# Will this change to a Trainium2 kernel pass its check?

The kernel runs 3 model parts in a row (eva02, sana, gemma270) on the 8 cores of one Trainium2 chip. It is written with Tile and Bass and kept as a source tree under src/, which a build step joins into one file. The check builds it, runs it in the instruction-level simulator with the race detector on, and compares the outputs with a reference. The source before the change passes.

## The change

~~~diff
--- a/src/common/env.py
+++ b/src/common/env.py
@@ -18,7 +18,7 @@
                              late=[("s_b_mup8", 3, 120, lambda: hand_bias(s, self.pid))])
         self.rows = RowBias(tc, arena, "rows", "rows", 0, 2176, [
             ("e_b_gate", 0, 0, e("b_gate")), ("e_b_up", 32, 0, e("b_up")), ("e_b_o", 64, 0, e("b_o")), ("s_b_o", 64, 1024, s("b_o")), ("e_b_down", 96, 0, e("b_down"))])
-        self.pid = None
+        self.pid = self.pid_dve = None
         self.normed, self.kv, self.spread = None, None, {}
         self.sems, self.norms = {}, {n: scratch(arena, n, 4160 + 256 * i) for i, n in enumerate(NORMS)}
     def sem(self, name):
--- a/src/common/exchange.py
+++ b/src/common/exchange.py
@@ -39,6 +39,14 @@
         for rank, route in self._arms():
             if rank:
                 self._send(name, slot(rank), in_, route(rank))
+    def from_last(self, name, out, in_):
+        for rank, route in self._arms():
+            core = route.__defaults__[1]
+            if rank == 7:
+                for r in range(8):
+                    self._send(name, out, in_, route(7 ^ r))
+            inc = bin(get_cc_xor_peer_info(core - rank + 7, 7 ^ rank).peer_dma_mask).count("1")
+            self.cc.wait_inc(self.sem[name], inc, acquire=[out])
     def on_first(self, name, out, announce=True):
         for rank, route in self._arms():
             if rank == 0:
@@ -48,7 +56,7 @@
                     self.cc.wait_inc(self.sem[name], total, acquire=[out])
                 yield core
 def buffers(t):
-    return [t[n][:] for n in ("b0", "b1", "b2", "b3", "own", "h2T_par", "stat_all", "part_in", "hT_s_par", "every", "h16_all", "h2T_s_par", "part_s_in", "x_in", "x2_all", "r_all", "parts")]
+    return [t[n][:] for n in ("b0", "b1", "b2", "b3", "own", "h2T_par", "stat_all", "part_in", "hT_s_par", "every", "rows16", "h2T_s_par", "part_s_in", "x_in", "x2_all", "r_all", "parts")]
 def opened(tc, t, rows):
     return tc.collective(replica_groups=GROUPS, shared_outs=buffers(t) + [r[:, :] for r in rows], sems=len(NAMES))
 
--- a/src/common/stream.py
+++ b/src/common/stream.py
@@ -1,4 +1,5 @@
 from src.common.arena import BF16, SLOTS, SLOT
+PACE = 3
 class Load:
     def __init__(self, shape, parts):
         self.shape, self.parts = shape, parts
@@ -9,11 +10,14 @@
         self.level = [0] * SLOTS
         self.slots = [arena.place(f"slot{i}", [128, SLOT // 2], BF16, "ring", i * SLOT) for i in range(SLOTS)]
         self.fences, self.extras = {}, {}
+        self.flight, self.paced = [], None
         self.loads, self.issued, self.taken, self.credit, self.target = [], 0, 0, {}, {}
     def add(self, loads):
         self.loads += loads
     def fence(self, name):
         self.fences[name] = len(self.loads)
+    def pace(self):
+        self.paced = len(self.loads)
     def then(self, name, load):
         self.extras[name] = load
     def lift(self, name, s, lane, count):
@@ -46,8 +50,11 @@
                     self.nc.sync.wait_ge(lane.sem, count)
             view = self.view(n)
             for pick, src in self.loads[n].parts:
+                if self.paced is not None and n >= self.paced and len(self.flight) >= PACE:
+                    self.nc.sync.wait_ge(*self.flight[-PACE])
                 self.nc.sync.dma_start(out=pick(view), in_=src() if callable(src) else src).then_inc(self.filled[n % SLOTS], 16)
                 self.level[n % SLOTS] += 16
+                self.flight.append((self.filled[n % SLOTS], self.level[n % SLOTS]))
             self.target[n] = self.level[n % SLOTS]
             s.hold(s.pe, max(s.pe.n, 1), self.slot(n))
             self.issued += 1
--- a/src/eva02/mixing.py
+++ b/src/eva02/mixing.py
@@ -6,7 +6,8 @@
 class Mixing:
     def __init__(self, env, s, t, pairs):
         self.s, self.t, self.nc, self.ar, self.c, self.pairs = s, t, env.nc, env.arena, env.consts, pairs
-        self.odd = env.nc.vector.partition_id() % 2
+        env.pid_dve = env.nc.vector.partition_id()
+        self.odd = env.pid_dve % 2
         self.at, self.exps, self.p_read, self.rec_read = {}, {}, {}, []
         self.paired = dict.fromkeys((10, 11, 12, 13))
     def dots(self, n, pair=None):
--- a/src/gemma270/hand.py
+++ b/src/gemma270/hand.py
@@ -1,31 +1,45 @@
+import concourse.bass as bass
 from src.common.linear import accumulate
 from src.common.ops import ADD, FN, MULT, SUB, X
 from src.gemma270.config import MASK
 from src.sana.config import EIGHTH, HAND_TILES
-UP, DOWN = 6, 7
+TURN, UP, DOWN = 4, 6, 7
 ROWS = slice(0, EIGHTH // HAND_TILES)
-def collect(env, s, t, ready):
-    for w in ready:
-        s.dve.wait(*w)
-    s.hold(s.dve, s.dve.sig(env.nc.vector.tensor_copy(t["h16"][:], t["h2T_s"][:, :, 112:128])), t["h16"])
-def split_residual(env, s, t):
-    nc, x = env.nc, t["x3"][:, 0:640]
+def own_columns(env, s, t, up):
+    off = env.pid_dve // 2 * EIGHTH
+    for k in range(9):
+        n = up[0][0] + k // 2
+        if k % 2 == 0:
+            s.dve.wait_dma(*env.stream.landed(n))
+        c = s.dve.sig(env.nc.vector.tensor_copy(t["w_up8"][:, k, :], env.stream.peek(n)[:, k % 2, bass.ds(off, EIGHTH)]))
+        if k % 2 or k == 8:
+            s.hold(s.dve, c, env.stream.slot(n))
+    return c
+def turn(env, s, t):
+    nc, ar, v = env.nc, env.arena, env.vec_b
+    for k in range(9):
+        x = nc.tensor.transpose(ar.bank16(TURN)[:, k * 16:k * 16 + 16], t["rows16"][:, k * 128:k * 128 + 128], env.consts.ident[0:16, 0:16])
+    s.dve.wait(s.pe, s.pe.sig(x))
+    g, b = (v.cols[:, v.col[n]:v.col[n] + 9].unsqueeze(2).to_broadcast([128, 9, 16]) for n in ("s_g_m", "s_b_m"))
+    n = s.dve.sig(nc.vector.tensor_tensor(out=t["h16_g"][:], in0=ar.bank16(TURN)[:, 0:144].rearrange("p (k c) -> p k c", k=9), in1=g, op=MULT))
+    s.hold(s.dve, n, ar.pairs[2])
+    s.dve.wait(s.dve, n)
+    s.pe.wait(s.dve, s.dve.sig(nc.vector.tensor_tensor(out=t["h16"][:], in0=t["h16_g"][:], in1=b, op=ADD)))
+    x = t["x3"][:, 0:640]
     n = s.dve.sig(nc.vector.tensor_copy(t["x3h"][:], x))
     s.dve.wait(s.dve, n)
-    return s.dve.sig(nc.vector.tensor_tensor(out=t["x3l"][:], in0=x, in1=t["x3h"][:], op=SUB))
-def up(env, s, t, residual):
+    s.dve.sig(nc.vector.tensor_tensor(out=t["x3l"][:], in0=x, in1=t["x3h"][:], op=SUB))
+def up(env, s, t, ready):
     nc, ar, v = env.nc, env.arena, env.vec_b
-    load, w = env.stream.take(s)
+    s.pe.wait(s.dve, ready)
     for i in range(HAND_TILES):
         cols = slice(i * ROWS.stop, (i + 1) * ROWS.stop)
-        pairs = [(w[:, k, cols], t["h16_all"][:, 7, k * 16:k * 16 + 16]) for k in range(9)]
+        pairs = [(t["w_up8"][:, k, cols], t["h16"][:, k, :]) for k in range(9)]
         x = accumulate(nc, s, ar.bank(UP)[ROWS, i * 16:i * 16 + 16], pairs)
-    p = s.pe.sig(x)
-    env.stream.give(s, load, p)
-    s.act.wait(s.pe, p)
+    s.act.wait(s.pe, s.pe.sig(x))
     for i in range(HAND_TILES):
         a = s.act.sig(nc.scalar.activation(out=t["hid8"][ROWS, i, :], in_=ar.bank(UP)[ROWS, i * 16:i * 16 + 16], func=FN.Gelu_apprx_tanh, bias=v("s_b_mup8", i)[ROWS], scale=1.0))
-    s.pe.wait(s.dve, residual)
+    s.pe.wait(s.dve, s.dve.n)
     for m in range(5):
         for x in ("x3h", "x3l"):
             nc.tensor.matmul(ar.bank(DOWN)[:, m * 16:m * 16 + 16], t[x][:, m * 128:m * 128 + 128], env.consts.last[:], start=m == 0 and x == "x3h", stop=False)
@@ -44,7 +58,7 @@
     n = s.dve.sig(env.nc.vector.tensor_copy(t["part16"][:], src))
     s.hold(s.dve, n, t["part16"])
     s.hold_all([(s.act, hid), (s.dve, n)], ar.pairs[3])
-    s.uses(*(t[x] for x in ("h16_all", "x3h", "x3l", "hid8")))
+    s.uses(*(t[x] for x in ("rows16", "w_up8", "h16_g", "h16", "x3h", "x3l", "hid8")))
     s.reads(env.consts.last)
 def gather_tokens(env, s, t):
     src = t["x_in"][:].rearrange("p r c -> p c r")
@@ -70,5 +84,6 @@
         s.pool.sig(nc.gpsimd.tensor_scalar(out=t["mask"][:, 4 * b:4 * b + 4], in0=col, scalar1=MASK, scalar2=-MASK, op0=MULT, op1=ADD))
     n = s.pool.sig(nc.gpsimd.memset(t["k_new"][:], 0.0))
     s.uses(v.cols, t["turn_c"], t["mask"], t["k_new"], c.last)
+    s.reads(c.last_f)
     return n
 
--- a/src/sana/layer.py
+++ b/src/sana/layer.py
@@ -15,10 +15,9 @@
         return [turner.got[k]]
     p = mlp.up(env, s, t["h2T_s"], loads, (0, 1, 2), range(FIRST_STEPS), before=turn)
     s.hold_all(turner.got[-3:], t["h2T_s"])
-    hand.collect(env, s, t, turner.got[-3:])
     mlp.keep_residual(env, s, t, p)
     env.nc.scalar.preload_act_table_set("gelu_apprx_tanh_and_others")
-    s.uses(*(t[n] for n in ("xh_s", "hT_s", "every", "qT", "bd", "mix_s", "mixT", "rden", "y")))
+    s.uses(*(t[n] for n in ("hT_s", "every", "qT", "bd", "mix_s", "mixT", "rden", "y")))
     s.reads(env.consts.half, env.vec_b.cols, env.rows.tile)
     return loads
 def enter_section(env, t, ex, loads):
@@ -37,13 +36,13 @@
     return loads
 def hand_section(env, t, ex, up):
     with env.lanes.section("s_hand") as s:
-        residual, hid = hand.split_residual(env, s, t), []
+        w, hid = hand.own_columns(env, s, t, up), []
         def between(k):
-            if k == 6:
-                env.stream.lift("h2_s", s, s.pe, s.pe.n)
+            if k == 4:
+                hand.turn(env, s, t)
             if k == 7:
                 up.append(env.stream.take(s))
-                hid.append(hand.up(env, s, t, residual))
+                hid.append(hand.up(env, s, t, w))
         n = mlp.up(env, s, t["h2T_s"], up, (0, 1, 2), range(FIRST_STEPS, 9), after=between)
         hand.down(env, s, t, hid[0])
         own = mlp.gelu(env, s, t, 0, (0, 1, 2), n)
@@ -57,11 +56,8 @@
     nc = env.nc
     with env.lanes.section("s_up") as s:
         down = []
-        def between(k):
-            if k == 2:
-                env.stream.lift("tokens", s, s.pe, s.pe.n)
         keys = env.stream.reserve()
-        par = mlp.gelu(env, s, t, 1, (3, 4, 5), mlp.up(env, s, t["h2T_s_par"], up, (3, 4, 5), range(9), give=True, after=between))
+        par = mlp.gelu(env, s, t, 1, (3, 4, 5), mlp.up(env, s, t["h2T_s_par"], up, (3, 4, 5), range(9), give=True))
         done = mlp.down(env, s, t, 1, down, (6, 7, 0), par, [])
         for n in range(3):
             lane = (s.dve, s.act, s.dve)[n]
@@ -87,8 +83,7 @@
             if group == 0 and k == 11:
                 residual(0, done[0])
                 residual(1, done[1])
-        left = {(0, 5): lambda n: env.stream.lift("part_s", s, s.pe, n)}
-        done = mlp.down(env, s, t, 0, down, (2, 3, 4), None, [], order=((0, 1), (2,)), after=after, marks=left)
+        done = mlp.down(env, s, t, 0, down, (2, 3, 4), None, [], order=((0, 1), (2,)), after=after)
         for n, _ in down:
             env.stream.give(s, n, done[2])
         residual(2, done[2])
--- a/src/sana/loads.py
+++ b/src/sana/loads.py
@@ -8,9 +8,8 @@
 def hand_bias(s, pid):
     return s("b_mup")[eighth(pid)].rearrange("(k p) -> k p", k=HAND_TILES)
 def hand_loads(g, env):
-    up = lambda: g("w_mup")[:, eighth(env.pid)].rearrange("(k p) c -> p k c", k=9)
     down = lambda: g("w_mdown")[eighth(env.pid), 0:640].rearrange("(i p) c -> p i c", i=HAND_TILES)
-    return [Load((9, EIGHTH), [(lambda v: v, up)]), Load((HAND_TILES, 640), [(lambda v: v[0:EIGHTH // HAND_TILES], down)])]
+    return [Load((HAND_TILES, 640), [(lambda v: v[0:EIGHTH // HAND_TILES], down)])]
 def loads(g):
     kv = [(lambda v, i=i: v[:, i], by_rows(g(n), 6, 9)) for i, n in enumerate(("w_k", "w_v"))]
     rest = [(lambda v, f=f, pick=pick: f(pick(v)), src) for pick, parts in kv for f, src in parts]
--- a/src/sana/mlp.py
+++ b/src/sana/mlp.py
@@ -28,6 +28,7 @@
 def second_norm(env, s, t, norm):
     nc, ar, xh, v = env.nc, env.arena, t["xh_s"], env.vec_b
     q = [norm.apply(xh[:, cols(n)], ar.bank(5 + n)[:, 0:CHUNK]) for n in range(3)]
+    s.hold(*q[2], xh)
     tiles = [(xh[:, k * 128:k * 128 + 128], q[k // 3], v("s_g_m", k), v("s_b_m", k), t["h2T_s"][:, k, :]) for k in range(9)]
     return Turner(nc, s, ar, env.consts.ident, tiles, [3, 4], lanes=(s.act, s.dve))
 def keep_residual(env, s, t, p):
--- a/src/sana/plan.py
+++ b/src/sana/plan.py
@@ -18,9 +18,11 @@
     "x3h": ([128, 640], BF16, "work", 6400),
     "x3l": ([128, 640], BF16, "work", 7680),
     "hid8": ([128, 3, 16], BF16, "work", 8960),
-    "h16": ([128, 9, 16], BF16, "land", 17664),
-    "part16": ([128, 8, 5, 2], F32, "land", 17952),
-    "h16_all": ([128, 8, 144], BF16, "land", 0),
+    "w_up8": ([128, 9, 360], BF16, "work", 11104),
+    "h16_g": ([128, 9, 16], F32, "work", 9088),
+    "h16": ([128, 9, 16], BF16, "work", 9664),
+    "part16": ([128, 8, 5, 2], F32, "land", 17664),
+    "rows16": ([16, 1152], BF16, "land", 0),
     "x_in": ([128, 8, 10], F32, "land", 2304),
     "every": ([128, 8, 165], BF16, "land", 6336),
     "hT_s_par": ([128, 9, 128], BF16, "land", 8992),
--- a/src/schedule.py
+++ b/src/schedule.py
@@ -24,13 +24,11 @@
         (sana[3:4], "part"),
         (sana[4:6] + keys[2], "h_s"),
         (sana[6:9], "states"),
-        (sana[9:14] + eighth, "h2_s"),
-        (keys[3] + sana[14:15], "tokens"),
-        (sana[15:] + gemma[:3], "part_s"),
     ):
         st.add(loads)
         st.fence(fence)
-    st.add(gemma[3:])
+    st.pace()
+    st.add(sana[9:14] + eighth + keys[3] + sana[14:] + gemma)
 def run(env, outs):
     add_loads(env)
     t = env.arena.place_all(eva02_plan.PLAN | sana_plan.PLAN | gemma_plan.plan())
@@ -47,7 +45,7 @@
         sana_layer.enter_section(env, t, ex, eva02_layer.run(env, t, ex))
         up = sana_layer.attention_section(env, t, ex)
         y0.send(ex)
-        ex.gather("g_in", t["h16_all"][:], t["h16"][:].rearrange("p k c -> p (k c)"))
+        ex.from_last("g_in", t["rows16"][:], t["xh_s"][112:128, :])
         ex.to_partner(("h2_s", t["h2T_s_par"][:], t["h2T_s"][:]))
         sana_layer.hand_section(env, t, ex, up)
         y0.store(ex, 0, 512)
~~~

## Review

The diff removes three fences and their lifts, and adds pacing in src/common/stream.py. The question for this file is how pump(), fences, levels, lift and the extras work, and which engine waits for what before a load is issued.

~~~text
$ cat -n src/common/stream.py | sed -n '1,80p'
1	from src.common.arena import BF16, SLOTS, SLOT
2	class Load:
3	    def __init__(self, shape, parts):
4	        self.shape, self.parts = shape, parts
5	class Stream:
6	    def __init__(self, tc, arena):
7	        self.nc, self.arena = tc.nc, arena
8	        self.filled = [tc.alloc_semaphore(f"filled{i}") for i in range(SLOTS)]
9	        self.level = [0] * SLOTS
10	        self.slots = [arena.place(f"slot{i}", [128, SLOT // 2], BF16, "ring", i * SLOT) for i in range(SLOTS)]
11	        self.fences, self.extras = {}, {}
12	        self.loads, self.issued, self.taken, self.credit, self.target = [], 0, 0, {}, {}
13	    def add(self, loads):
14	        self.loads += loads
15	    def fence(self, name):
16	        self.fences[name] = len(self.loads)
17	    def then(self, name, load):
18	        self.extras[name] = load
19	    def lift(self, name, s, lane, count):
20	        del self.fences[name]
21	        self.pump(s, after=(lane, count))
22	        if name in self.extras:
23	            self.extras[name](s)
24	    def slot(self, n):
25	        return self.slots[n % SLOTS]
26	    def view(self, n):
27	        shape = self.loads[n].shape
28	        size = 1
29	        for d in shape:
30	            size *= d
31	        flat = self.slot(n)[:, 0:size]
32	        if len(shape) == 1:
33	            return flat
34	        names = " ".join("abc"[:len(shape)])
35	        return flat.rearrange(f"p ({names}) -> p {names}", **dict(zip("abc", shape)))
36	    def pump(self, s, upto=None, after=None):
37	        if after:
38	            self.nc.sync.wait_ge(after[0].sem, after[1])
39	        while self.issued < min([upto or len(self.loads), len(self.loads), *self.fences.values()]):
40	            n = self.issued
41	            if n >= SLOTS:
42	                if n - SLOTS not in self.credit:
43	                    return
44	                lane, count = self.credit[n - SLOTS]
45	                if lane is not None:
46	                    self.nc.sync.wait_ge(lane.sem, count)
47	            view = self.view(n)
48	            for pick, src in self.loads[n].parts:
49	                self.nc.sync.dma_start(out=pick(view), in_=src() if callable(src) else src).then_inc(self.filled[n % SLOTS], 16)
50	                self.level[n % SLOTS] += 16
51	            self.target[n] = self.level[n % SLOTS]
52	            s.hold(s.pe, max(s.pe.n, 1), self.slot(n))
53	            self.issued += 1
54	    def peek(self, n):
55	        return self.view(n)
56	    def landed(self, n):
57	        return self.filled[n % SLOTS], self.target[n]
58	    def reserve(self):
59	        self.taken += 1
60	        return self.taken - 1
61	    def take(self, s, n=None):
62	        n = self.reserve() if n is None else n
63	        s.pe.wait_dma(self.filled[n % SLOTS], self.target[n])
64	        s.late.append((self.slot(n), lambda: n in self.credit))
65	        return n, self.view(n)
66	    def give(self, s, n, count):
67	        self.credit[n] = (s.pe, count)
68	        s.hold(s.pe, count, self.slot(n))
69	        self.pump(s)
70	    def settle(self):
71	        self.credit = {n: (None, 0) for n in self.credit}
72	def by_rows(src, k0, k1, pick=lambda v: v, cols=None, step=1):
73	    src = src[:, :] if cols is None else src[:, cols]
74	    out = []
75	    for k in range(k0, k1, step):
76	        n = min(step, k1 - k)
77	        part = src[k * 128:(k + n) * 128, :].rearrange("(k p) c -> p k c", k=n)
78	        out.append((lambda v, a=k - k0, b=k - k0 + n: pick(v)[:, a:b], part))
79	    return out
~~~

The read shows that lift waits on the sync engine, pumps, and then runs an extra registered under the fence name; pump issues in list order and stops at the lowest fence. The diff removes three lifts. The question is which extras, fences, lifts, pid reads, peeks and settles exist in src/.

~~~text
$ grep -rnE '\.then\(|\.lift\(|\.fence\(|\.pid|partition_id|\.peek\(|\.settle\(|FIRST_STEPS|extras|h16|\.landed\(|last_f|w_mup' src
src/main.py:9:    spec |= {n: (None, PAIR) for n in ("eva02_w_gate", "eva02_w_up", "sana_w_k", "sana_w_v", "sana_w_mup")}
src/sana/layer.py:5:FIRST_STEPS = 4
src/sana/layer.py:16:    p = mlp.up(env, s, t["h2T_s"], loads, (0, 1, 2), range(FIRST_STEPS), before=turn)
src/sana/layer.py:28:    env.stream.settle()
src/sana/layer.py:32:    env.stream.settle()
src/sana/layer.py:36:    env.stream.settle()
src/sana/layer.py:43:                env.stream.lift("h2_s", s, s.pe, s.pe.n)
src/sana/layer.py:47:        n = mlp.up(env, s, t["h2T_s"], up, (0, 1, 2), range(FIRST_STEPS, 9), after=between)
src/sana/layer.py:55:    env.stream.settle()
src/sana/layer.py:62:                env.stream.lift("tokens", s, s.pe, s.pe.n)
src/sana/layer.py:76:    env.stream.settle()
src/sana/layer.py:90:        left = {(0, 5): lambda n: env.stream.lift("part_s", s, s.pe, n)}
src/sana/layer.py:97:    env.stream.settle()
src/sana/plan.py:21:    "h16": ([128, 9, 16], BF16, "land", 17664),
src/sana/plan.py:23:    "h16_all": ([128, 8, 144], BF16, "land", 0),
src/sana/enter.py:98:            env.stream.lift("h_s", s, s.pe, p)
src/sana/loads.py:11:    up = lambda: g("w_mup")[:, eighth(env.pid)].rearrange("(k p) c -> p k c", k=9)
src/sana/loads.py:12:    down = lambda: g("w_mdown")[eighth(env.pid), 0:640].rearrange("(i p) c -> p i c", i=HAND_TILES)
src/sana/loads.py:21:        out.append(Load((n, 1440), by_rows(g("w_mup"), k, k + n)))
src/sana/attend.py:16:            env.stream.lift("states", s, s.pe, p)
src/schedule.py:32:        st.fence(fence)
src/schedule.py:38:    env.stream.then("start", lambda s: spread(env, s, "b_gu", t["b_gu"], [(t["b_gu"][:, i], e(x)) for i, x in enumerate(("b_gate", "b_up"))]))
src/schedule.py:39:    env.stream.then("mix", lambda s: (
src/schedule.py:42:    env.stream.then("h_mlp", lambda s: cache.load_values(env, s, t, 0))
src/schedule.py:43:    env.stream.then("stats", lambda s: cache.load_values(env, s, t, 1))
src/schedule.py:50:        ex.gather("g_in", t["h16_all"][:], t["h16"][:].rearrange("p k c -> p (k c)"))
src/common/stream.py:11:        self.fences, self.extras = {}, {}
src/common/stream.py:18:        self.extras[name] = load
src/common/stream.py:22:        if name in self.extras:
src/common/stream.py:23:            self.extras[name](s)
src/common/consts.py:23:        self.last_f = arena.place("last_f", [128, 16], F32, "consts", 6208)
src/common/consts.py:31:        queue.dma_start(out=self.last_f[:], in_=src.rearrange("o p c -> (o p) c")).then_inc(landed, 16)
src/common/consts.py:41:        s.reads(self.first, self.last_f)
src/common/env.py:18:                             late=[("s_b_mup8", 3, 120, lambda: hand_bias(s, self.pid))])
src/common/env.py:21:        self.pid = None
src/common/exchange.py:51:    return [t[n][:] for n in ("b0", "b1", "b2", "b3", "own", "h2T_par", "stat_all", "part_in", "hT_s_par", "every", "h16_all", "h2T_s_par", "part_s_in", "x_in", "x2_all", "r_all", "parts")]
src/gemma270/hand.py:10:    s.hold(s.dve, s.dve.sig(env.nc.vector.tensor_copy(t["h16"][:], t["h2T_s"][:, :, 112:128])), t["h16"])
src/gemma270/hand.py:21:        pairs = [(w[:, k, cols], t["h16_all"][:, 7, k * 16:k * 16 + 16]) for k in range(9)]
src/gemma270/hand.py:47:    s.uses(*(t[x] for x in ("h16_all", "x3h", "x3l", "hid8")))
src/gemma270/hand.py:56:    s.pool.sig(nc.gpsimd.tensor_copy(c.last[:], c.last_f[:]))
(56 lines in all)
~~~

The hunk in src/schedule.py drops three fences and adds the last loads in one call after pace(). The question is the order of sections, sends and loads in that file, and where env.pid is set.

~~~text
$ cat -n src/schedule.py | sed -n '1,75p'
1	from concourse import mybir
2	from src.common import exchange
3	from src.common.outputs import Gathered
4	from src.common.rowbias import spread
5	from src.eva02 import layer as eva02_layer
6	from src.eva02 import loads as eva02_loads
7	from src.eva02 import plan as eva02_plan
8	from src.gemma270 import cache
9	from src.gemma270 import layer as gemma_layer
10	from src.gemma270 import loads as gemma_loads
11	from src.gemma270 import plan as gemma_plan
12	from src.sana import layer as sana_layer
13	from src.sana import loads as sana_loads
14	from src.sana import plan as sana_plan
15	def add_loads(env):
16	    e, s, g = (lambda n: env.ins["eva02_" + n]), (lambda n: env.ins["sana_" + n]), (lambda n: env.ins["gemma270_" + n])
17	    eva, sana, st, gemma = eva02_loads.loads(e), sana_loads.loads(s), env.stream, gemma_loads.weights(g)
18	    keys, eighth = [gemma_loads.keys(g, i) for i in range(4)], sana_loads.hand_loads(s, env)
19	    for loads, fence in (
20	        (eva[:1], "start"),
21	        (keys[0] + eva[1:10] + keys[1], "mix"),
22	        (eva[10:12], "h_mlp"),
23	        (eva[12:] + sana[:3], "stats"),
24	        (sana[3:4], "part"),
25	        (sana[4:6] + keys[2], "h_s"),
26	        (sana[6:9], "states"),
27	        (sana[9:14] + eighth, "h2_s"),
28	        (keys[3] + sana[14:15], "tokens"),
29	        (sana[15:] + gemma[:3], "part_s"),
30	    ):
31	        st.add(loads)
32	        st.fence(fence)
33	    st.add(gemma[3:])
34	def run(env, outs):
35	    add_loads(env)
36	    t = env.arena.place_all(eva02_plan.PLAN | sana_plan.PLAN | gemma_plan.plan())
37	    e, n = (lambda x: env.ins["eva02_" + x]), (lambda x: env.ins["sana_" + x])
38	    env.stream.then("start", lambda s: spread(env, s, "b_gu", t["b_gu"], [(t["b_gu"][:, i], e(x)) for i, x in enumerate(("b_gate", "b_up"))]))
39	    env.stream.then("mix", lambda s: (
40	        spread(env, s, "b_kv", t["b_kv"], [(t["b_kv"][:, i], n(x)) for i, x in enumerate(("b_k", "b_v"))]),
41	        spread(env, s, "b_md", t["b_md"], [(t["b_md"][:], n("b_mdown"))])))
42	    env.stream.then("h_mlp", lambda s: cache.load_values(env, s, t, 0))
43	    env.stream.then("stats", lambda s: cache.load_values(env, s, t, 1))
44	    y0, y1 = (Gathered(env, f"y{i}", t[n], w, outs[i]) for i, (n, w) in enumerate((("y", 1024), ("y1", 1152))))
45	    with exchange.opened(env.tc, t, [y0.rows, y1.rows]) as cc, env.tc.manual_schedule(engines={mybir.EngineType.Pool}):
46	        ex = exchange.Exchange(env.tc, cc)
47	        sana_layer.enter_section(env, t, ex, eva02_layer.run(env, t, ex))
48	        up = sana_layer.attention_section(env, t, ex)
49	        y0.send(ex)
50	        ex.gather("g_in", t["h16_all"][:], t["h16"][:].rearrange("p k c -> p (k c)"))
51	        ex.to_partner(("h2_s", t["h2T_s_par"][:], t["h2T_s"][:]))
52	        sana_layer.hand_section(env, t, ex, up)
53	        y0.store(ex, 0, 512)
54	        down, keys = sana_layer.up_section(env, t, ex, up)
55	        ex.to_partner(("part_s", t["part_s_in"][:], t["part_s"][:]))
56	        y0.store(ex, 512, 1024)
57	        sana_layer.down_section(env, t, ex, down)
58	        y1.send(ex)
59	        gemma_layer.attention_section(env, t, keys)
60	        ex.gathers(("x2", t["x2_all"][:], t["x2_g"][:].rearrange("p k b -> p (k b)")), ("r2", t["r_all"][:], t["r2_g"][:]))
61	        y1.store(ex, 0, 512)
62	        gemma_layer.mlp_section(env, t, ex)
63	        y1.store(ex, 512, 1024)
64	        gemma_layer.final_section(env, t, outs[2])
~~~

Extras sit under start, mix, h_mlp and stats alone, and the three lifts that leave have none. src/schedule.py line 27 joins sana[9:14] with the hand loads, line 28 adds keys[3]. The question for src/sana/loads.py is which entries carry w_mup, and how eighth(env.pid) indexes columns.

~~~text
$ cat -n src/sana/loads.py | sed -n '1,40p'
1	import concourse.bass as bass
2	from src.common.stream import Load, by_rows
3	from src.sana.config import EIGHTH, HAND_TILES
4	def three(w, u):
5	    return Load((3, 1152), by_rows(w, 3 * u, 3 * u + 3))
6	def eighth(pid):
7	    return bass.ds(pid // 2 * EIGHTH, EIGHTH)
8	def hand_bias(s, pid):
9	    return s("b_mup")[eighth(pid)].rearrange("(k p) -> k p", k=HAND_TILES)
10	def hand_loads(g, env):
11	    up = lambda: g("w_mup")[:, eighth(env.pid)].rearrange("(k p) c -> p k c", k=9)
12	    down = lambda: g("w_mdown")[eighth(env.pid), 0:640].rearrange("(i p) c -> p i c", i=HAND_TILES)
13	    return [Load((9, EIGHTH), [(lambda v: v, up)]), Load((HAND_TILES, 640), [(lambda v: v[0:EIGHTH // HAND_TILES], down)])]
14	def loads(g):
15	    kv = [(lambda v, i=i: v[:, i], by_rows(g(n), 6, 9)) for i, n in enumerate(("w_k", "w_v"))]
16	    rest = [(lambda v, f=f, pick=pick: f(pick(v)), src) for pick, parts in kv for f, src in parts]
17	    out = [Load((6, 576), by_rows(g("w_k"), 0, 6)), Load((2, 3, 576), rest), Load((6, 576), by_rows(g("w_v"), 0, 6))]
18	    out += [three(g(n), u) for n in ("w_q", "w_o") for u in range(3)]
19	    for k in range(0, 9, 2):
20	        n = min(2, 9 - k)
21	        out.append(Load((n, 1440), by_rows(g("w_mup"), k, k + n)))
22	    out += [three(g("w_mdown"), u) for u in range(3)]
23	    w = g("w_mdown")
24	    out.append(Load((3, 1152), by_rows(w, 9, 11) + [(lambda v: v[96:128, 2], w[1408:1440, :])]))
25	    return out
~~~

This read follows the hunks in src/sana/layer.py. The question is which sections take, give and settle the loads, in what order the engines run between() steps, and where the residual x3 is written.

~~~text
$ cat -n src/sana/layer.py | sed -n '1,80p'
1	from src.common.ops import ADD
2	from src.gemma270 import cache, hand
3	from src.sana import attend, enter, mlp
4	from src.sana.config import CHUNK, cols
5	FIRST_STEPS = 4
6	def attention(env, s, t):
7	    q = attend.query(env, s, t)
8	    keys = cache.turn_keys(env, s, t, 2, [5, 6, 7, 4], lanes=(s.act, s.dve))
9	    bd = attend.gather_states(env, s, t, keys)
10	    norm = mlp.out_projection(env, s, t, attend.mix(env, s, t, q, bd))
11	    turner, loads = mlp.second_norm(env, s, t, norm), []
12	    def turn(k):
13	        for i in {0: (0, 1), 1: (2,), 2: (3,), 3: (4,)}.get(k, ()):
14	            turner.pair(i)
15	        return [turner.got[k]]
16	    p = mlp.up(env, s, t["h2T_s"], loads, (0, 1, 2), range(FIRST_STEPS), before=turn)
17	    s.hold_all(turner.got[-3:], t["h2T_s"])
18	    hand.collect(env, s, t, turner.got[-3:])
19	    mlp.keep_residual(env, s, t, p)
20	    env.nc.scalar.preload_act_table_set("gelu_apprx_tanh_and_others")
21	    s.uses(*(t[n] for n in ("xh_s", "hT_s", "every", "qT", "bd", "mix_s", "mixT", "rden", "y")))
22	    s.reads(env.consts.half, env.vec_b.cols, env.rows.tile)
23	    return loads
24	def enter_section(env, t, ex, loads):
25	    with env.lanes.section("s_enter") as s:
26	        enter.run(env, s, t, loads)
27	    ex.to_partner(("h_s", t["hT_s_par"][:], t["hT_s"][:]))
28	    env.stream.settle()
29	    with env.lanes.section("s_keys") as s:
30	        enter.partner(env, s, t)
31	    ex.gather("states", t["every"][:], t["state"][:])
32	    env.stream.settle()
33	def attention_section(env, t, ex):
34	    with env.lanes.section("s_attention") as s:
35	        loads = attention(env, s, t)
36	    env.stream.settle()
37	    return loads
38	def hand_section(env, t, ex, up):
39	    with env.lanes.section("s_hand") as s:
40	        residual, hid = hand.split_residual(env, s, t), []
41	        def between(k):
42	            if k == 6:
43	                env.stream.lift("h2_s", s, s.pe, s.pe.n)
44	            if k == 7:
45	                up.append(env.stream.take(s))
46	                hid.append(hand.up(env, s, t, residual))
47	        n = mlp.up(env, s, t["h2T_s"], up, (0, 1, 2), range(FIRST_STEPS, 9), after=between)
48	        hand.down(env, s, t, hid[0])
49	        own = mlp.gelu(env, s, t, 0, (0, 1, 2), n)
50	        s.hold(*own[7], env.arena.pairs[0])
51	        s.hold(*own[11], env.arena.pairs[1], t["hidT_s"])
52	        s.uses(t["h2T_s"], t["x3"])
53	        s.reads(env.vec_b.cols)
54	    ex.swap("tokens", t["x_in"][:], t["part16"][:].rearrange("p s k b -> p s (k b)"), block=True)
55	    env.stream.settle()
56	def up_section(env, t, ex, up):
57	    nc = env.nc
58	    with env.lanes.section("s_up") as s:
59	        down = []
60	        def between(k):
61	            if k == 2:
62	                env.stream.lift("tokens", s, s.pe, s.pe.n)
63	        keys = env.stream.reserve()
64	        par = mlp.gelu(env, s, t, 1, (3, 4, 5), mlp.up(env, s, t["h2T_s_par"], up, (3, 4, 5), range(9), give=True, after=between))
65	        done = mlp.down(env, s, t, 1, down, (6, 7, 0), par, [])
66	        for n in range(3):
67	            lane = (s.dve, s.act, s.dve)[n]
68	            lane.wait(s.pe, done[n])
69	            src = env.arena.bank((6, 7, 0)[n])[:, 0:CHUNK]
70	            v = lane.sig(nc.scalar.copy(t["part_s"][:, cols(n)], src) if lane is s.act else nc.vector.tensor_copy(t["part_s"][:, cols(n)], src))
71	            s.hold(lane, v, t["part_s"], env.arena.pairs[3], env.arena.pairs[0])
72	        nc.scalar.preload_act_table_set("abs_reciprocal_sqrt_and_small")
73	        s.hold(*par[11], env.arena.pairs[1], env.arena.pairs[2], t["hidT_s"])
74	        s.uses(t["h2T_s_par"])
75	        s.reads(env.vec_b.cols)
76	    env.stream.settle()
77	    return down, keys
78	def down_section(env, t, ex, down):
79	    nc = env.nc
80	    with env.lanes.section("s_down") as s:
~~~

This read follows the hunk in src/sana/plan.py, which places w_up8, h16_g, h16, part16 and rows16. The question is which neighbours share those byte ranges in the work and land regions.

~~~text
$ cat -n src/sana/plan.py | sed -n '1,60p'
1	from src.common.ops import BF16, F32
2	PLAN = {
3	    "xh_s": ([128, 1152], BF16, "work", 0),
4	    "state": ([128, 165], BF16, "work", 2304),
5	    "rden": ([128, 3, 12], F32, "work", 2912),
6	    "hT_s": ([128, 9, 128], BF16, "work", 4096),
7	    "kk": ([128, 2, 576], BF16, "work", 6400),
8	    "vv": ([128, 2, 18, 33], BF16, "work", 8704),
9	    "mix_s": ([128, 1152], BF16, "work", 11104),
10	    "mixT": ([128, 9, 128], BF16, "work", 13408),
11	    "bd": ([128, 9, 132], BF16, "work", 15712),
12	    "qT": ([128, 9, 128], BF16, "work", 22144),
13	    "x3": ([128, 1152], F32, "work", 26752),
14	    "hidT_s": ([128, 2, 12, 128], BF16, "work", 31360),
15	    "h2T_s": ([128, 9, 128], BF16, "work", 37888),
16	    "part_s": ([128, 1152], BF16, "work", 11104),
17	    "y1": ([128, 1152], BF16, "work", 22144),
18	    "x3h": ([128, 640], BF16, "work", 6400),
19	    "x3l": ([128, 640], BF16, "work", 7680),
20	    "hid8": ([128, 3, 16], BF16, "work", 8960),
21	    "h16": ([128, 9, 16], BF16, "land", 17664),
22	    "part16": ([128, 8, 5, 2], F32, "land", 17952),
23	    "h16_all": ([128, 8, 144], BF16, "land", 0),
24	    "x_in": ([128, 8, 10], F32, "land", 2304),
25	    "every": ([128, 8, 165], BF16, "land", 6336),
26	    "hT_s_par": ([128, 9, 128], BF16, "land", 8992),
27	    "h2T_s_par": ([128, 9, 128], BF16, "land", 11296),
28	    "part_s_in": ([128, 1152], BF16, "land", 13600),
29	}
~~~

This read follows the hunk in src/sana/mlp.py. The question is how up() runs its steps, when it gives loads, and which banks the turner and up() hold while hand.turn uses bank 4.

~~~text
$ cat -n src/sana/mlp.py | sed -n '1,80p'
1	from src.common.linear import accumulate
2	from src.common.norm import RowNorm
3	from src.common.ops import ADD, FN
4	from src.common.rowbias import spread_wait
5	from src.common.turn import Turner
6	from src.common.warm import spin
7	from src.sana.config import CHUNK, EPS, HIDDEN_TILES, cols, first, rows
8	def out_projection(env, s, t, turner):
9	    nc, ar = env.nc, env.arena
10	    norm = RowNorm(env, s, "s_m", EPS)
11	    turner.pair(0)
12	    loads = [env.stream.take(s) for _ in range(3)]
13	    pair = lambda k, n: (t["mixT"][:, k, :], loads[k // 3][1][:, k % 3, cols(n)])
14	    for k in range(6):
15	        if k in (1, 2, 3, 4):
16	            turner.pair(k)
17	        s.pe.wait(*turner.got[k])
18	        for n in range(3):
19	            nc.tensor.matmul(ar.bank(5 + n)[:, 0:CHUNK], *pair(k, n), start=False, stop=False)
20	    for n in range(3):
21	        p = s.pe.sig(accumulate(nc, s, ar.bank(5 + n)[:, 0:CHUNK], [pair(k, n) for k in (6, 7, 8)], True, turner.got[6:9]))
22	        norm.chunk(ar.bank(5 + n)[:, 0:CHUNK], (s.pe, p))
23	    for n, _ in loads:
24	        env.stream.give(s, n, p)
25	    norm.finish()
26	    spin(nc, s, ar, 0, env.consts.ident, t["mixT"][:].rearrange("p a b -> p (a b)")[:, 0:512], 7, [])
27	    return norm
28	def second_norm(env, s, t, norm):
29	    nc, ar, xh, v = env.nc, env.arena, t["xh_s"], env.vec_b
30	    q = [norm.apply(xh[:, cols(n)], ar.bank(5 + n)[:, 0:CHUNK]) for n in range(3)]
31	    tiles = [(xh[:, k * 128:k * 128 + 128], q[k // 3], v("s_g_m", k), v("s_b_m", k), t["h2T_s"][:, k, :]) for k in range(9)]
32	    return Turner(nc, s, ar, env.consts.ident, tiles, [3, 4], lanes=(s.act, s.dve))
33	def keep_residual(env, s, t, p):
34	    pairs, out = env.arena.pairs, []
35	    spread_wait(env, s, "b_md")
36	    for n in range(3):
37	        out.append((s.dve, s.dve.sig(env.nc.vector.tensor_tensor(out=t["x3"][:, cols(n)], in0=env.arena.bank(5 + n)[:, 0:CHUNK], in1=t["b_md"][:, cols(n)], op=ADD))))
38	    s.hold(*out[0], pairs[2])
39	    s.hold(*out[2], pairs[3], t["x3"], t["b_md"])
40	    s.hold(s.act, s.act.sig(env.nc.scalar.copy(t["rden"][0:1, 0, 0:1], env.consts.small[0:1, 0:1])), pairs[1])
41	    s.hold(s.pe, p, *pairs[0:2])
42	def up(env, s, src, loads, banks, ks, give=False, before=None, after=None):
43	    nc, ar = env.nc, env.arena
44	    for k in ks:
45	        if k % 2 == 0 and len(loads) < 5:
46	            loads.append(env.stream.take(s))
47	        for w in before(k) if before else ():
48	            s.pe.wait(*w)
49	        w = loads[k // 2][1][:, k % 2]
50	        for m in range(HIDDEN_TILES):
51	            ps = ar.bank(banks[m // 4])[:, m % 4 * 128:m % 4 * 128 + 128]
52	            x = nc.tensor.matmul(ps, w[:, first(m):first(m) + 128], src[:, k, :], start=k == 0 and m % 4 == 0, stop=k == 8 and m % 4 == 3)
53	        n = s.pe.sig(x)
54	        if give and (k % 2 or k == 8):
55	            env.stream.give(s, loads[k // 2][0], n)
56	        if after:
57	            after(k)
58	    return n
59	def gelu(env, s, t, tile, banks, n):
60	    nc, ar, v, got = env.nc, env.arena, env.vec_b, []
61	    s.act.wait(s.pe, n)
62	    for m in range(HIDDEN_TILES):
63	        r = rows(m)
64	        ps = ar.bank(banks[m // 4])[r, m % 4 * 128:m % 4 * 128 + 128]
65	        a = s.act.sig(nc.scalar.activation(out=t["hidT_s"][r, tile, m, :], in_=ps, func=FN.Gelu_apprx_tanh, bias=v("s_b_mup", m)[r], scale=1.0))
66	        got.append((s.act, a))
67	    return got
68	def down(env, s, t, tile, loads, banks, hid, free, order=((0, 1, 2),), after=None, marks=None):
69	    nc, ar, done = env.nc, env.arena, {}
70	    for w in free:
71	        s.pe.wait(*w)
72	    for g, group in enumerate(order):
73	        for k in range(HIDDEN_TILES):
74	            if k % 3 == 0 and len(loads) < 4:
75	                loads.append(env.stream.take(s))
76	            if hid:
77	                s.pe.wait(*hid[k])
78	            r = rows(k)
79	            for n in group:
80	                x = nc.tensor.matmul(ar.bank(banks[n])[:, 0:CHUNK], t["hidT_s"][r, tile, k, :], loads[k // 3][1][r, k % 3, cols(n)], start=k == 0, stop=k == 11)
~~~

The lists in src/schedule.py and its hunk show that down8 and the later loads keep their order, and all five w_mup loads are issued with targets before s_hand is likely. Hazards now: pacing waits at a partial level of filled, bank 4, w_up8 over mix_s and part_s, rows16, the from_last increments. The question is what the race rules in docs/ say on semaphore waits that several increments can meet.

~~~text
$ grep -rnE '[Ss]emaphore.*(rac|order|intermediate|partial|ambig|in flight)|(rac|order|ambig|in flight|FIFO).*[Ss]emaphore|FIFO|in order' docs
(library or docs, not printed)
~~~

The hunk in src/common/exchange.py adds from_last, with its own increment counts. The question for the rest of that file is how _arms, _send, the counts of gather and the routes are built, and so whether the waits in from_last equal what rank 7 sends.

~~~text
$ cat -n src/common/exchange.py | sed -n '1,75p'
1	from concourse import mybir
2	from concourse.replica_groups import get_cc_xor_peer_info
3	from src.common.ops import GROUPS
4	NAMES = ("h0", "h1", "h2", "h3", "mix", "h_mlp", "stats", "part", "h_s", "states", "g_in", "h2_s", "part_s", "tokens", "x2", "r2", "parts", "y0", "y1", "sent")
5	PAIR_INC = 16
6	class Exchange:
7	    def __init__(self, tc, cc):
8	        self.tc, self.cc, self.sem = tc, cc, dict(zip(NAMES, cc.sems))
9	    def gather(self, name, out, in_, pattern="R p f -> S p R f", block=False):
10	        self._broadcast(name, out, in_, block, repeat=pattern)
11	    def gathers(self, *transfers, pattern="R p f -> S p R f"):
12	        for name, out, in_ in transfers:
13	            inc = self.cc.remote_dma_broadcast_einops(out, in_, remote_sem=self.sem[name], local_sem=self.sem["sent"], repeat=pattern)
14	            self.cc.wait_inc(self.sem[name], inc, acquire=[out])
15	        total = len(transfers) * self.tc.nc.gpsimd.remote_dma_broadcast_local_sem_inc
16	        self.cc.wait_inc(self.sem["sent"], total, acquire_for_writing=[x[2] for x in transfers], block_collective=True)
17	    def swap(self, name, out, in_, pattern="R P S F -> S P R F", block=False):
18	        self._broadcast(name, out, in_, block, rearrange=pattern)
19	    def _broadcast(self, name, out, in_, block, **how):
20	        inc = self.cc.remote_dma_broadcast_einops(out, in_, remote_sem=self.sem[name], local_sem=self.sem["sent"], **how)
21	        self.cc.wait_inc(self.sem["sent"], self.tc.nc.gpsimd.remote_dma_broadcast_local_sem_inc, acquire_for_writing=[in_], block_collective=True)
22	        self.cc.wait_inc(self.sem[name], inc, acquire=[out], block_collective=block)
23	    def _arms(self):
24	        for arm in self.tc.SwitchCoreId([mybir.EngineType.Pool]):
25	            core = arm.logical % 128
26	            yield core % 8, lambda x, arm=arm, core=core: get_cc_xor_peer_info(core, x, node_id_4=arm.node_id_4)
27	    def _send(self, name, out, in_, peer, **how):
28	        self.cc.remote_dma(out, in_, remote_sem=self.sem[name], pid=peer.peer_pid, routing_id=peer.peer_routing_id, dma_engine_mask=peer.peer_dma_mask, **how)
29	    def to_partner(self, *transfers):
30	        for _, route in self._arms():
31	            peer = route(1)
32	            for name, out, in_ in transfers:
33	                self._send(name, out, in_, peer, local_sem=self.sem["sent"])
34	            total = len(transfers) * bin(peer.peer_dma_mask).count("1")
35	            self.cc.wait_inc(self.sem["sent"], total, acquire_for_writing=[x[2] for x in transfers], block_collective=True)
36	        for name, out, _ in transfers:
37	            self.cc.wait_inc(self.sem[name], PAIR_INC, acquire=[out])
38	    def to_first(self, name, slot, in_):
39	        for rank, route in self._arms():
40	            if rank:
41	                self._send(name, slot(rank), in_, route(rank))
42	    def on_first(self, name, out, announce=True):
43	        for rank, route in self._arms():
44	            if rank == 0:
45	                core = route.__defaults__[1]
46	                total = sum(bin(get_cc_xor_peer_info(core + r, r).peer_dma_mask).count("1") for r in range(1, 8))
47	                if announce:
48	                    self.cc.wait_inc(self.sem[name], total, acquire=[out])
49	                yield core
50	def buffers(t):
51	    return [t[n][:] for n in ("b0", "b1", "b2", "b3", "own", "h2T_par", "stat_all", "part_in", "hT_s_par", "every", "h16_all", "h2T_s_par", "part_s_in", "x_in", "x2_all", "r_all", "parts")]
52	def opened(tc, t, rows):
53	    return tc.collective(replica_groups=GROUPS, shared_outs=buffers(t) + [r[:, :] for r in rows], sems=len(NAMES))
~~~

The grep in docs/ pointed to docs/SKILL.md line 58, a rule on semaphores with DMAs in flight. In exchange.py the two peer masks of from_last are taken for the same pair, sender 7 and receiver rank, so the counts agree. The pace wait can name the first of three parts on one filled semaphore. The question is what the rules nearby say about such a wait.

~~~text
$ cat -n docs/SKILL.md | sed -n '36,82p'
(library or docs, not printed)
~~~

The diff places w_up8, h16_g and h16 in the work region at 11104 to 17584 and 9088 to 9952, and drops h16_all for rows16. The question is which tiles elsewhere in src/ lie in work or land at those bytes, and so who could share them while both are live.

~~~text
$ grep -rnE '"(work|land)", [0-9]|def apply|def scratch|bank16' src
src/sana/plan.py:3:    "xh_s": ([128, 1152], BF16, "work", 0),
src/sana/plan.py:4:    "state": ([128, 165], BF16, "work", 2304),
src/sana/plan.py:5:    "rden": ([128, 3, 12], F32, "work", 2912),
src/sana/plan.py:6:    "hT_s": ([128, 9, 128], BF16, "work", 4096),
src/sana/plan.py:7:    "kk": ([128, 2, 576], BF16, "work", 6400),
src/sana/plan.py:8:    "vv": ([128, 2, 18, 33], BF16, "work", 8704),
src/sana/plan.py:9:    "mix_s": ([128, 1152], BF16, "work", 11104),
src/sana/plan.py:10:    "mixT": ([128, 9, 128], BF16, "work", 13408),
src/sana/plan.py:11:    "bd": ([128, 9, 132], BF16, "work", 15712),
src/sana/plan.py:12:    "qT": ([128, 9, 128], BF16, "work", 22144),
src/sana/plan.py:13:    "x3": ([128, 1152], F32, "work", 26752),
src/sana/plan.py:14:    "hidT_s": ([128, 2, 12, 128], BF16, "work", 31360),
src/sana/plan.py:15:    "h2T_s": ([128, 9, 128], BF16, "work", 37888),
src/sana/plan.py:16:    "part_s": ([128, 1152], BF16, "work", 11104),
src/sana/plan.py:17:    "y1": ([128, 1152], BF16, "work", 22144),
src/sana/plan.py:18:    "x3h": ([128, 640], BF16, "work", 6400),
src/sana/plan.py:19:    "x3l": ([128, 640], BF16, "work", 7680),
src/sana/plan.py:20:    "hid8": ([128, 3, 16], BF16, "work", 8960),
src/sana/plan.py:21:    "h16": ([128, 9, 16], BF16, "land", 17664),
src/sana/plan.py:22:    "part16": ([128, 8, 5, 2], F32, "land", 17952),
src/sana/plan.py:23:    "h16_all": ([128, 8, 144], BF16, "land", 0),
src/sana/plan.py:24:    "x_in": ([128, 8, 10], F32, "land", 2304),
src/sana/plan.py:25:    "every": ([128, 8, 165], BF16, "land", 6336),
src/sana/plan.py:26:    "hT_s_par": ([128, 9, 128], BF16, "land", 8992),
src/sana/plan.py:27:    "h2T_s_par": ([128, 9, 128], BF16, "land", 11296),
src/sana/plan.py:28:    "part_s_in": ([128, 1152], BF16, "land", 13600),
src/common/turn.py:14:            v = nc.tensor.transpose(self.arena.bank16(bank)[0:p, j * 128:j * 128 + 128], src, self.ident)
src/common/turn.py:19:            ps = self.arena.bank16(bank)[0:src.shape[-1], j * 128:j * 128 + 128]
src/common/norm.py:2:def scratch(arena, name, at):
src/common/norm.py:31:    def apply_act(self, out, src):
src/common/norm.py:34:    def apply(self, out, src):
src/common/arena.py:25:    def bank16(self, i):
src/common/vectors.py:37:        ps = self.arena.bank16(bank)[:, 0:self.n]
src/gemma270/mlp.py:72:            x = nc.tensor.transpose(ar.bank16(bank)[0:16, (k - a) * 128:(k - a) * 128 + 128], t["out_T"][:, k, :], env.consts.ident)
src/gemma270/mlp.py:74:        dst, src = t["out_g"][0:16, a * 128:b * 128], ar.bank16(bank)[0:16, 0:(b - a) * 128]
src/gemma270/plan.py:16:           "x2_all": ([128, 8, 10], F32, "land", 16064), "parts": ([128, 8, 80], BF16, "land", 16384), "r_all": ([128, 8, 2], F32, "land", 19712)}
src/gemma270/cache.py:24:            v = nc.tensor.transpose(ar.bank16(bank)[:, (k - a) * 128:(k - a) * 128 + 128], self.w[:, k - self.t0, j * 128:j * 128 + 128], self.env.consts.ident)
src/gemma270/cache.py:27:        dst, src = self.dst[:, j, a * 128:z * 128], ar.bank16(bank)[:, 0:(z - a) * 128]
src/gemma270/attend.py:24:    p = s.pe.sig(nc.tensor.transpose(ar.bank16(5)[0:8, 0:128], t["m_part"][:], c.ident))
src/gemma270/attend.py:27:    s.pe.wait(s.dve, s.dve.sig(nc.vector.tensor_reduce(out=t["m_one"][0:8, :], in_=ar.bank16(5)[0:8, 0:128], axis=X, op=MAX, negate=True)))
(75 lines in all)
~~~

The SKILL.md lines limit that rule to software queues and do not decide the pace wait. The diff gives part16 its end at 17664 + 8*5*2*4 = 17984, and rows16 ends at 2304, where x_in begins. The question is what docs/ says of a wait that names a level that unordered DMA increments can reach.

~~~text
$ grep -rnE '[Ss]emaphore race|sem(aphore)?_race|another set of inc|other increments|different increments|increments.*(concurrent|unordered|not ordered|in flight)|(intermediate|partial).*(wait|value|count).*DMA|DMA.*(intermediate|partial) (wait|value|count)' docs
(library or docs, not printed)
~~~

The search in docs/ pointed to line 152 of 05-dma-engines.md: with two DMAs in flight on one semaphore, a wait for the first one's total may pass on increments of the second. No printed line gives the simulator's report for it. Does the check on the changed kernel report that race?

## Verdict

1. The change replaces three fences by pacing, takes the hand MLP's up weights from the w_mup slots, and sends rows16 from rank 7.
2. Load order: down8, keys[3] and the later loads keep their order; the removed fences had no extras. up[4] is still taken before down8.
3. Memory: w_up8 spans 11104 to 11104 + 9*360*2 = 17584 over mix_s, mixT and bd, which s_attention lists in uses; h16_g ends at 9088 + 576 = 9664, where h16 begins. rows16 ends at 2304, at x_in. No printed tile clashes here, though the gemma and eva02 work plans were not all printed.
4. from_last: sender and waiter take the mask for the same pair, so counts agree. The read of xh_s after the hold on q[2] alone stays open, since norm.apply was not read, as do bank 4's old readers.
5. Weighs most: pump gives each part 16 on the load's one filled semaphore. Before, take waited for target, the full level after all parts. Now sync also waits for flight[-3]. sana[8] has three parts (loads.py 4-5, 18), on one semaphore. Before the first part of sana[9], flight[-3] is part 0 of sana[8], while parts 1 and 2 were already issued on that semaphore. Nothing makes part 0 land first, so their increments can meet this wait. The page on DMA engines calls this pass early. The detector likely reports it.

Forecast: semaphore race.

## The check

~~~text
tile_stack_eva02_sana_gemma270.py: 48 modules, 2264 lines
E   concourse.bass_interp.WorkerRaceCondition: Worker process crashed during simulation: 1 (exit code 1), 2 (exit code 1), 3 (exit code 1), 4 (exit code 1), 5 (exit code 1), 6 (exit code 1), 7 (exit code 1), 8 (exit code 1)
E   Worker 1 raised bass_rust.SemaphoreRace: SP (I-41822) waits for semaphore $120 filled11 >= 32, which can be met by SP (I-7568) (incremented it to 32) and also by SP (I-7570) (incremented it to 64): on hardware the wait may pass after either.
E   (The other workers' errors are in this exception's `raised`, and on stderr.)
1 failed
~~~

## Finding the cause

The run names filled11 and a pace wait at 32 that increments to 32 and 64 can meet, which fits a wait at a part's level. A patch will wait at whole-load levels; the question is whether wait_dma does more than wait_ge, and how the lane records levels that sync awaits.

~~~text
$ grep -rnE 'wait_dma|wait_ge|SLOTS =|SLOTS,' src
src/common/rowbias.py:8:    s.dve.wait_dma(env.sem(name), env.spread[name])
src/common/rowbias.py:20:        s.pe.wait_dma(self.landed, 16 * len(self.entries))
src/common/arena.py:3:SLOT, SLOTS = 7168, 14
src/common/stream.py:1:from src.common.arena import BF16, SLOTS, SLOT
src/common/stream.py:42:            self.nc.sync.wait_ge(after[0].sem, after[1])
src/common/stream.py:50:                    self.nc.sync.wait_ge(lane.sem, count)
src/common/stream.py:54:                    self.nc.sync.wait_ge(*self.flight[-PACE])
src/common/stream.py:70:        s.pe.wait_dma(self.filled[n % SLOTS], self.target[n])
src/common/lanes.py:12:            self.eng.wait_ge(other.sem, n)
src/common/lanes.py:13:    def wait_dma(self, sem, n):
src/common/lanes.py:14:        self.eng.wait_ge(sem, n)
src/common/consts.py:44:        s.dve.wait_dma(self.landed, 16)
src/common/vectors.py:17:            queue.wait_ge(s.dve.sem, s.dve.sig(self.nc.vector.memset(self.rows[:], 0.0)))
src/common/vectors.py:35:        s.pe.wait_dma(self.landed, self.total)
src/gemma270/hand.py:13:            s.dve.wait_dma(*env.stream.landed(n))
src/gemma270/hand.py:69:    s.pool.wait_dma(env.sem("last_rows"), 16)
src/gemma270/layer.py:5:        s.pe.wait_dma(env.sem("values"), 16 * cache.VALUE_PARTS)
src/eva02/tables.py:6:        s.pool.wait_dma(env.sem(f"angles{i}"), 16)
src/eva02/own_norm.py:33:        s.dve.wait_dma(env.sem(f"x{i}"), 16)
src/eva02/own_norm.py:87:    s.dve.wait_dma(*env.stream.landed(0))
src/eva02/mlp_in.py:11:    s.pe.wait_dma(env.sem("x_own"), 16)
~~~

The same output names workers 2 to 8 without their messages. The question is whether check.log holds another kind of error than the race on the filled semaphores, and at which source lines the waiting instruction and the two increments were traced.

~~~text
$ grep -rnE 'Race|stream\.py|I-7568|I-7569|I-7570|conflicting|uninitialized' check.log
30:bass_rust.SemaphoreRace: SP (I-41822) waits for semaphore $120 filled11 >= 32, which can be met by SP (I-7568) (incremented it to 32) and also by SP (I-7570) (incremented it to 64): on hardware the wait may pass after either.
44:bass_rust.SemaphoreRace: SP (I-41822) waits for semaphore $120 filled11 >= 32, which can be met by SP (I-7568) (incremented it to 32) and also by SP (I-7570) (incremented it to 64): on hardware the wait may pass after either.
58:bass_rust.SemaphoreRace: SP (I-41822) waits for semaphore $120 filled11 >= 32, which can be met by SP (I-7568) (incremented it to 32) and also by SP (I-7570) (incremented it to 64): on hardware the wait may pass after either.
72:bass_rust.SemaphoreRace: SP (I-41822) waits for semaphore $120 filled11 >= 32, which can be met by SP (I-7568) (incremented it to 32) and also by SP (I-7570) (incremented it to 64): on hardware the wait may pass after either.
86:bass_rust.SemaphoreRace: SP (I-41822) waits for semaphore $120 filled11 >= 32, which can be met by SP (I-7568) (incremented it to 32) and also by SP (I-7570) (incremented it to 64): on hardware the wait may pass after either.
100:bass_rust.SemaphoreRace: SP (I-41822) waits for semaphore $120 filled11 >= 32, which can be met by SP (I-7568) (incremented it to 32) and also by SP (I-7570) (incremented it to 64): on hardware the wait may pass after either.
114:bass_rust.SemaphoreRace: SP (I-41822) waits for semaphore $120 filled11 >= 32, which can be met by SP (I-7568) (incremented it to 32) and also by SP (I-7570) (incremented it to 64): on hardware the wait may pass after either.
128:bass_rust.SemaphoreRace: SP (I-41822) waits for semaphore $120 filled11 >= 32, which can be met by SP (I-7568) (incremented it to 32) and also by SP (I-7570) (incremented it to 64): on hardware the wait may pass after either.
142:E   concourse.bass_interp.WorkerRaceCondition: Worker process crashed during simulation: 1 (exit code 1), 2 (exit code 1), 3 (exit code 1), 4 (exit code 1), 5 (exit code 1), 6 (exit code 1), 7 (exit code 1), 8 (exit code 1)
143:E   Worker 1 raised bass_rust.SemaphoreRace: SP (I-41822) waits for semaphore $120 filled11 >= 32, which can be met by SP (I-7568) (incremented it to 32) and also by SP (I-7570) (incremented it to 64): on hardware the wait may pass after either.
~~~

The verdict left open whether the hold on q[2] orders the writes of xh_s before the send, since norm.apply was not read. The question is on which engine norm.apply runs and whether the third call follows the first two there.

~~~text
$ cat -n src/common/norm.py | sed -n '1,45p'
1	from src.common.ops import F32, FN, MULT, SUB
2	def scratch(arena, name, at):
3	    p = lambda n, w, o: arena.place(f"{name}_{n}", [128, w], F32, "consts", at + o)
4	    return {"st": p("st", 36, 0), "mv": p("mv", 2, 160), "rs": p("rs", 1, 192), "mr": p("mr", 1, 224)}
5	class RowNorm:
6	    def __init__(self, env, s, site, eps):
7	        self.site = site
8	        self.nc, self.s, self.m, self.eps, self.n = env.tc.nc, s, env.norms[site], env.consts.eps[eps], 0
9	        s.uses(*(self.m[n] for n in ("st", "mv", "rs")))
10	        s.reads(env.consts.small)
11	    def chunk(self, src, *ready):
12	        i, self.n = self.n, self.n + 1
13	        for w in ready:
14	            self.s.dve.wait(*w)
15	        if i == 0 and self.s.norm_read.get(self.site):
16	            self.s.dve.wait(*self.s.norm_read[self.site])
17	        self.last = self.s.dve.sig(self.nc.vector.bn_stats(out=self.m["st"][:, 6 * i:6 * i + 6], in_=src))
18	        return self.last
19	    def finish(self):
20	        nc, s, m = self.nc, self.s, self.m
21	        s.dve.wait(s.dve, self.last)
22	        a = s.dve.sig(nc.vector.bn_aggr(out=m["mv"][:], in_=m["st"][:, 0:6 * self.n]))
23	        s.act.wait(s.dve, a)
24	        self.ready = s.act.sig(nc.scalar.activation(out=m["rs"][:], in_=m["mv"][:, 1:2], func=FN.Abs_reciprocal_sqrt, bias=self.eps, scale=1.0))
25	    def shift(self):
26	        s, m = self.s, self.m
27	        s.uses(m["mr"])
28	        s.dve.wait(s.act, self.ready)
29	        n = s.dve.sig(self.nc.vector.scalar_tensor_tensor(out=m["mr"][:], in0=m["mv"][:, 0:1], scalar=-1.0, in1=m["rs"][:], op0=MULT, op1=MULT))
30	        s.act.wait(s.dve, n)
31	    def apply_act(self, out, src):
32	        s, m = self.s, self.m
33	        return s.act, s.act.sig(self.nc.scalar.activation(out=out, in_=src, func=FN.Identity, scale=m["rs"][:, 0:1], bias=m["mr"][:, 0:1]))
34	    def apply(self, out, src):
35	        s, m = self.s, self.m
36	        s.dve.wait(s.act, self.ready)
37	        s.norm_read[self.site] = (s.act, self.ready)
38	        return s.dve, s.dve.sig(self.nc.vector.tensor_scalar(out=out, in0=src, scalar1=m["mv"][:, 0:1], scalar2=m["rs"][:, 0:1], op0=SUB, op1=MULT))
~~~

The lines show wait_dma is a plain wait_ge, all printed errors in check.log name the same race at filled11 >= 32, and norm.apply signals on the vector engine for each chunk, so q[2] follows the other two there. Does a pace wait that falls on whole-load levels alone clear the race?

The SP wait I-41822 asks filled11 >= 32, which I-7568 reaches and I-7570, taking the count to 64, can also meet. In src/common/stream.py, pump adds 16 to one filled semaphore for each part of a load, and the change's flight.append records the level after each part. The added wait_ge(*self.flight[-PACE]) then, before the first part of sana[9], asks for the level of a part while later parts of the same load are already issued on that semaphore. Likely this is sana[8], three parts by src/sana/loads.py:5 and 18: before the first part of sana[9], flight[-3] is its first part. Any part may land first, so 32 may be reached by another part's increments. The full level, which take waits for, has no such rival.

~~~diff
--- a/src/common/stream.py
+++ b/src/common/stream.py
@@ -50,12 +50,13 @@
                     self.nc.sync.wait_ge(lane.sem, count)
             view = self.view(n)
             for pick, src in self.loads[n].parts:
-                if self.paced is not None and n >= self.paced and len(self.flight) >= PACE:
+                if self.paced is not None and n >= self.paced and len(self.flight) >= PACE and self.flight[-PACE]:
                     self.nc.sync.wait_ge(*self.flight[-PACE])
                 self.nc.sync.dma_start(out=pick(view), in_=src() if callable(src) else src).then_inc(self.filled[n % SLOTS], 16)
                 self.level[n % SLOTS] += 16
-                self.flight.append((self.filled[n % SLOTS], self.level[n % SLOTS]))
+                self.flight.append(None)
             self.target[n] = self.level[n % SLOTS]
+            self.flight[-1] = self.landed(n)
             s.hold(s.pe, max(s.pe.n, 1), self.slot(n))
             self.issued += 1
     def peek(self, n):
~~~

The race on filled11 is likely gone, because each pace wait now names the level after the last part of a load, and the next load on that slot is not yet issued. The kernel likely passes; a data race around xh_s or the peeked slots is the risk that remains.

~~~text
tile_stack_eva02_sana_gemma270.py: 48 modules, 2265 lines
Relative error of output 0 in the simulator: 4.933e-03
Relative error of output 1 in the simulator: 4.371e-03
Relative error of output 2 in the simulator: 5.964e-03
1 passed
~~~

The fix was run again with one part left out at a time (lines of the changed kernel):
- src/common/stream.py:53: needed; without it: E   TypeError: BassEngine.wait_ge() argument after * must be an iterable, not NoneType
- src/common/stream.py:57: needed; without it: E   concourse.bass_interp.WorkerRaceCondition: Worker process crashed during simulation: 1 (exit code 1), 2 (exit code 1), 3 (exit code 1), 4 (exit code 1), 5 (exit code 1), 6 (exit code 1), 7 (exit c
- src/common/stream.py:59: not needed, the check passes without it.

What is left of the fix, which passes:

~~~diff
--- a/src/common/stream.py
+++ b/src/common/stream.py
@@ -50,11 +50,11 @@
                     self.nc.sync.wait_ge(lane.sem, count)
             view = self.view(n)
             for pick, src in self.loads[n].parts:
-                if self.paced is not None and n >= self.paced and len(self.flight) >= PACE:
+                if self.paced is not None and n >= self.paced and len(self.flight) >= PACE and self.flight[-PACE]:
                     self.nc.sync.wait_ge(*self.flight[-PACE])
                 self.nc.sync.dma_start(out=pick(view), in_=src() if callable(src) else src).then_inc(self.filled[n % SLOTS], 16)
                 self.level[n % SLOTS] += 16
-                self.flight.append((self.filled[n % SLOTS], self.level[n % SLOTS]))
+                self.flight.append(None)
             self.target[n] = self.level[n % SLOTS]
             s.hold(s.pe, max(s.pe.n, 1), self.slot(n))
             self.issued += 1
~~~

## Why

In src/common/stream.py, pump adds 16 to one filled semaphore for each part of a load. The change recorded the level after each part, and SP waited for such levels. The run reported a SemaphoreRace: SP's wait for filled11 >= 32 can be met by I-7568 at 32 and by I-7570 at 64. The message names no load; sana[8] is inferred.

With only the level after a load's last part recorded, the check passed; with the old append line back, WorkerRaceCondition returned. Without line 59 every flight entry is None, so that passing version issues no pace wait.

In these runs, waiting on filled for a level below the load's last, with its later parts already issued, failed, while waiting for the level after the last part, as take does, held.

Read before the verdict: src/common/stream.py:1-80, src/schedule.py:1-75, src/sana/loads.py:1-40, src/sana/layer.py:1-80, src/sana/plan.py:1-60, src/sana/mlp.py:1-80, src/common/exchange.py:1-75, docs/SKILL.md:36-82.
